# Will this change to a Trainium2 kernel pass its check?

The kernel runs 4 model parts in a row (deberta, fastc, griffin, zamba) on the 8 cores of one Trainium2 chip. It is written with Tile and Bass and kept as a source tree under src/, which a build step joins into one file. The check builds it, runs it in the instruction-level simulator with the race detector on, and compares the outputs with a reference. The source before the change passes.

## The change

~~~diff
--- a/src/common/exchange.py
+++ b/src/common/exchange.py
@@ -1,6 +1,7 @@
 from concourse import mybir
 from concourse.libnrt import PhysicalAddress, get_dma_mask_from_physical, logical_to_physical_core_id
-from src.common.kit import CORES, GROUPS
+CORES = 8
+GROUPS = [list(range(CORES))]
 ROOT_ENGINES = 2
 def route_to_root(arm):
     rank = arm.logical % CORES
@@ -10,27 +11,28 @@
     first = rank * ROOT_ENGINES
     mask = sum(1 << usable[(first + i) % len(usable)] for i in range(ROOT_ENGINES))
     return rank, PhysicalAddress.from_phys(root), mask
-class Exchange:
-    def __init__(self, kit):
-        self.kit = kit
-    def send(self, dst, src, *, root=None, **pattern):
-        reducing = "reduce" in pattern
-        outs = [dst] + ([root.buf] if root else [])
-        with self.kit.tc.collective(replica_groups=GROUPS, shared_outs=outs, shared_ins=[src] if reducing else [], sems=len(outs)) as cc:
-            inc = cc.remote_dma_broadcast_einops(dst, src, remote_sem=cc.sems[0], **pattern)
-            cc.wait_inc(cc.sems[0], inc, acquire=[dst], acquire_for_writing=[src] if reducing else [])
-            if root:
-                self.deliver(cc, cc.sems[1], root)
-    def to_root(self, root):
-        with self.kit.tc.collective(replica_groups=GROUPS, shared_outs=[root.buf], sems=1) as cc:
-            self.deliver(cc, cc.sems[0], root)
-    def deliver(self, cc, sem, root):
+class Part:
+    def __init__(self, buf, place, src=None):
+        self.buf, self.place, self.src = buf, place, src
+class Window:
+    def __init__(self, kit, dsts, root=None):
+        self.kit, self.dsts, self.root = kit, dsts, root
+        outs = dsts + ([root.buf] if root else [])
+        self.block = kit.tc.collective(replica_groups=GROUPS, shared_outs=outs, sems=len(outs))
+        self.cc = self.block.__enter__()
+    def post(self, i, src, **pattern):
+        cc, dst = self.cc, self.dsts[i]
+        inc = cc.remote_dma_broadcast_einops(dst, src, remote_sem=cc.sems[i], **pattern)
+        cc.wait_inc(cc.sems[i], inc, acquire=[dst])
+        return self
+    def deliver(self, src):
+        cc, root, sem = self.cc, self.root, self.cc.sems[len(self.dsts)]
         for arm in self.kit.tc.SwitchCoreId([mybir.EngineType.Pool]):
             rank, pa, mask = route_to_root(arm)
-            cc.remote_dma(root.place(rank), root.src, remote_sem=sem, pid=pa.pnc, routing_id=pa.rid, dma_engine_mask=mask)
+            cc.remote_dma(root.place(rank), src, remote_sem=sem, pid=pa.pnc, routing_id=pa.rid, dma_engine_mask=mask)
             if rank == 0:
                 cc.wait_inc(sem, CORES * ROOT_ENGINES, acquire=[root.buf])
-class Part:
-    def __init__(self, buf, place, src):
-        self.buf, self.place, self.src = buf, place, src
+        return self
+    def close(self):
+        self.block.__exit__(None, None, None)
 
--- a/src/common/export.py
+++ b/src/common/export.py
@@ -1,13 +1,12 @@
-from src.common.exchange import Part
-def rows(k, index, src):
-    n, f = src.shape
-    buf = k.nc.dram_tensor(f"root_out{index}", [8 * n, f], src.dtype)[:, :]
-    return Part(buf, lambda r: buf[r * n : (r + 1) * n, :], src)
-def columns(k, index, src):
-    p, a, f = src.shape
-    buf = k.nc.dram_tensor(f"root_out{index}", [a * p, 8 * f], src.dtype)[:, :]
-    parts = buf.rearrange("(a p) f -> p a f", p=p)
-    return Part(buf, lambda r: parts[:, :, r * f : (r + 1) * f], src)
+from src.common.exchange import CORES, Part
+from src.common.kit import BF
+def rows(k, index, n, f):
+    buf = k.nc.dram_tensor(f"root_out{index}", [CORES * n, f], BF)[:, :]
+    return Part(buf, lambda r: buf[r * n : (r + 1) * n, :])
+def columns(k, index, a, f):
+    buf = k.nc.dram_tensor(f"root_out{index}", [a * 128, CORES * f], BF)[:, :]
+    parts = buf.rearrange("(a p) f -> p a f", p=128)
+    return Part(buf, lambda r: parts[:, :, r * f : (r + 1) * f])
 def store(k, index, part):
     k.nc.sync.dma_start(out=k.outs[index][:, :], in_=part.buf, cond=k.pid < 1)
 
--- a/src/common/fold.py
+++ b/src/common/fold.py
@@ -1,7 +1,7 @@
-from src.common.kit import ALU, F32
+from src.common.kit import AF, ALU, F32
 def fold(k, out, raw, gain, n_k):
     for kt in range(n_k):
         t = k.sb("fold_t", [128, raw.shape[2]], F32)
-        k.nc.gpsimd.tensor_scalar(out=t[:], in0=raw[:, n_k + kt, :], scalar1=gain(n_k + kt), scalar2=1.0, op0=ALU.mult, op1=ALU.mult)
+        k.nc.scalar.activation(out=t[:], in_=raw[:, n_k + kt, :], func=AF.Copy, scale=gain(n_k + kt))
         k.nc.vector.scalar_tensor_tensor(out=out[:, kt, :], in0=raw[:, kt, :], scalar=gain(kt), in1=t[:], op0=ALU.mult, op1=ALU.add)
 
--- a/src/common/kit.py
+++ b/src/common/kit.py
@@ -1,8 +1,7 @@
 from concourse import bass, mybir
+from src.common.exchange import CORES, Window
 BF, F32 = mybir.dt.bfloat16, mybir.dt.float32
 AF, ALU = mybir.ActivationFunctionType, mybir.AluOpType
-CORES = 8
-GROUPS = [list(range(CORES))]
 ds = bass.ds
 class Kit:
     def __init__(self, tc, ins, outs):
@@ -10,13 +9,17 @@
         self.ins = {n: h[tuple(slice(None) for _ in h.shape)] for n, h in ins.items()}
         self.t = {}
         self.pid = self.nc.partition_id()
-        self.arena = self.stream = self.exchange = self.consts = None
+        self.arena = self.stream = self.window = None
     def sb(self, name, shape, dtype=BF):
         tile = self.arena.sb(name, shape, dtype)
         self.t[name] = tile
         return tile
     def ps(self, bank, shape, dtype=F32):
         return self.arena.ps(bank, shape, dtype)
+    def open(self, *dsts, root=None):
+        if self.window:
+            self.window.close()
+        self.window = Window(self, list(dsts), root)
     def __getitem__(self, name):
         return self.t[name]
 
--- /dev/null
+++ b/src/common/reduce.py
@@ -0,0 +1,5 @@
+from src.common.exchange import CORES
+from src.common.matmul import accumulate
+def add_up(k, ps, got):
+    accumulate(k.nc, ps, [(k["ident"][:], got[:, r, :]) for r in range(CORES)])
+
--- a/src/common/rms.py
+++ b/src/common/rms.py
@@ -1,7 +1,7 @@
 from src.common.arena import Span
 from src.common.kit import AF, BF, F32
 def spans(prefix, n, first, last):
-    return [Span(f"{prefix}_sq", 2 * n, first, last, copies=2), Span(f"{prefix}_ss", 4 * n, first, last), Span(f"{prefix}_ss8", 4 * n, first, last),
+    return [Span(f"{prefix}_sq", 2 * n, first, last, copies=2), Span(f"{prefix}_ss", 4 * n, first, last), 
             Span(f"{prefix}_rms", 4 * n, first, last), Span(f"{prefix}_rb", 4 * n, first, last)]
 def own_squares(k, prefix, bank, tiles):
     n = tiles[0].shape[1]
@@ -13,10 +13,6 @@
     row = k.sb(f"{prefix}_ss", [1, n], F32)
     k.nc.vector.tensor_copy(out=row[:], in_=ps[:1])
     return row
-def gather(k, prefix, row, root=None):
-    every = k.sb(f"{prefix}_ss8", [8, row.shape[1]], F32)
-    k.exchange.send(every[:], row[:], repeat="R p t -> S (R p) t", root=root)
-    return every
 def spread(k, prefix, bank, every, count, eps):
     n = every.shape[1]
     ps = k.ps(bank, [128, n], F32)
--- a/src/deberta/attention.py
+++ b/src/deberta/attention.py
@@ -5,7 +5,8 @@
 def run(k):
     sc, tr, mx = Banks(k, [0, 2], 2), Banks(k, [4, 5]), Banks(k, [6, 7])
     ps, out = None, k.sb("d_mix", [128, 2, Q])
-    k.nc.gpsimd.memset(out[64:128, 1, :], 0.0)
+    k.nc.vector.memset(out[64:128, 1, :], 0.0)
+    k.open(k.sb("d_mixr", [128, 2, 8, RUN])[:])
     for h in range(HPC):
         at = 64 * (h % 2)
         q, key = k[f"d_q{h // 2}"][at : at + 64], k[f"d_k{h // 2}"][at : at + 64]
@@ -19,6 +20,5 @@
         if h > 0:
             n = 128 if h == 1 else 64
             k.nc.vector.tensor_copy(out=out[:n, h // 2, ::-1], in_=ps[:n])
-    got = k.sb("d_mixr", [128, 2, 8, RUN])
-    k.exchange.send(got[:], out[:], rearrange="R p h (S t) -> S p h R t")
+    k.window.post(0, out[:], rearrange="R p h (S t) -> S p h R t")
 
--- a/src/fastc/attention.py
+++ b/src/fastc/attention.py
@@ -7,6 +7,7 @@
     nc = k.nc
     sc, tr, mx = Banks(k, [0, 2], 2), Banks(k, [4, 5]), Banks(k, [6, 7])
     out = k.sb("f_mix", [64, 8, WIN])
+    k.open(k.sb("f_mixr", [64, 8, WIN])[:])
     for half in range(2):
         pT = k.sb("sm_pT", [128, softmax.KT, HALF], BF)
         for qt in range(3):
@@ -21,6 +22,5 @@
     for dst, src in (((slice(1, 8), left), (slice(0, 7), slice(OWN - EDGE, OWN))), ((0, left), (7, slice(OWN - EDGE, OWN))),
                      ((slice(0, 7), right), (slice(1, 8), slice(0, EDGE))), ((7, right), (0, slice(0, EDGE)))):
         nc.gpsimd.tensor_copy(out=out[(slice(None), *dst)], in_=out[(slice(None), *src)])
-    got = k.sb("f_mixr", [64, 8, WIN])
-    k.exchange.send(got[:], out[:].rearrange("p s t -> p (s t)"), rearrange="R p (S t) -> S p R t")
+    k.window.post(0, out[:].rearrange("p s t -> p (s t)"), rearrange="R p (S t) -> S p R t")
 
--- a/src/fastc/plan.py
+++ b/src/fastc/plan.py
@@ -10,7 +10,7 @@
         s("f_n", D * 2, "f.ffn1", "f.end", copies=2), s("f_hT", KD * WIN * 2, "f.ffn1", "f.end", copies=2),
         s("f_hid1", KF * OWN * 2, "f.ffn1"), s("f_hid2", KF * OWN * 2, "f.ffn2"),
         s("f_xb1", D * 4, "d.end", "f.ffn1"), s("f_x1", D * 4, "f.ffn1", "f.out"), s("f_x1b", D * 4, "f.qkv", "f.out"),
-        s("f_hall", KD * TOKENS * 2, "f.qkv"), s("f_edge", D * 4, "f.ffn1", "f.out"),
+        s("f_hall", KD * TOKENS * 2, "f.ffn1", "f.qkv"), s("f_edge", D * 4, "f.ffn1", "f.out"),
         s("f_cs", 6 * 128 * 2, "d.in", "d.qkv", copies=2), s("f_C", TOKENS * 2, "d.qkv", "f.qkv"), s("f_S", TOKENS * 2, "d.qkv", "f.qkv"),
         s("f_sign", 8, "d.in", "d.qkv"), s("f_mask", 40, "d.in", "f.conv"), s("f_side", 8, "d.in", "f.conv"),
         s("f_perm", WIN * 2, "d.in", "f.conv"), s("f_diag", TAPS * KD * 256, "d.in", "f.conv"),
--- a/src/fastc/qkv.py
+++ b/src/fastc/qkv.py
@@ -4,22 +4,24 @@
 from src.common.matmul import accumulate
 from src.fastc.config import D, EDGE, EPS, HD, KD, OWN, TOKENS, WIN
 HALF = TOKENS // 2
+def expect(k, root):
+    k.t["f_edges"] = every = k.nc.dram_tensor("f_edges", [64, D], F32)
+    k.open(k.sb("f_hall", [128, KD, TOKENS])[:], every[:, :], root=root)
 def gather(k):
     nc, cols, x1 = k.nc, k["f_cols_"], k["f_x1"]
     n, hT = k.sb("f_n", [OWN, D]), k.sb("f_hT", [128, KD, OWN])
     mean, rstd = norms.layer_stats(k, x1[:OWN], EPS)
     norms.normalize(k, n[:], x1[:OWN], mean, rstd)
     norms.turn(k, Banks(k, [4, 5]), n[:], KD, norms.affine_evac(k, hT, lambda f: cols.at("g_a", f), lambda f: cols.at("b_a", f)))
-    hall = k.sb("f_hall", [128, KD, TOKENS])
-    k.exchange.send(hall[:], hT[:], repeat="R p k t -> S p k (R t)")
-def edges(k, root):
+    k.window.post(0, hT[:], repeat="R p k t -> S p k (R t)").deliver(k["y0"][:])
+def edges(k):
     nc, x1 = k.nc, k["f_x1"]
-    mine, every = k.sb("f_edge", [2 * EDGE, D], F32), nc.dram_tensor("f_edges", [64, D], F32)
-    nc.sync.dma_start(out=mine[:EDGE], in_=x1[:EDGE])
-    nc.sync.dma_start(out=mine[EDGE:], in_=x1[OWN - EDGE : OWN])
-    k.exchange.send(every[:, :], mine[:], repeat="R p f -> S (R p) f", root=root)
-    nc.sync.dma_start(out=x1[OWN : OWN + EDGE], in_=every[ds((k.pid + 7) % 8 * 8 + EDGE, EDGE), :])
-    nc.sync.dma_start(out=x1[OWN + EDGE : WIN], in_=every[ds((k.pid + 1) % 8 * 8, EDGE), :])
+    mine, every = k.sb("f_edge", [2 * EDGE, D], F32), k["f_edges"]
+    nc.gpsimd.dma_start(out=mine[:EDGE], in_=x1[:EDGE])
+    nc.gpsimd.dma_start(out=mine[EDGE:], in_=x1[OWN - EDGE : OWN])
+    k.window.post(1, mine[:], repeat="R p f -> S (R p) f")
+    nc.gpsimd.dma_start(out=x1[OWN : OWN + EDGE], in_=every[ds((k.pid + 7) % 8 * 8 + EDGE, EDGE), :])
+    nc.gpsimd.dma_start(out=x1[OWN + EDGE : WIN], in_=every[ds((k.pid + 1) % 8 * 8, EDGE), :])
     x1b = k.sb("f_x1b", [WIN, D], F32)
     nc.gpsimd.tensor_tensor(out=x1b[:], in0=x1[:WIN], in1=k["f_bo"][:WIN], op=ALU.add)
 def project(k):
@@ -43,8 +45,8 @@
         ps = banks.take([128, HD], F32)
         accumulate(nc, ps[:], [(hall[:, f, t * 128 : (t + 1) * 128], w[:, f, 256:320]) for f in range(KD)])
         nc.vector.tensor_tensor(out=va[:, t, :], in0=ps[:], in1=k["f_bv"][:], op=ALU.add)
-def run(k, root):
+def run(k):
     gather(k)
-    edges(k, root)
+    edges(k)
     project(k)
 
--- a/src/griffin/channels.py
+++ b/src/griffin/channels.py
@@ -1,7 +1,8 @@
 from src.griffin.config import EXT, KR, PART, TOKENS
-def gather(k, name, main, ext):
+def expect(k, name):
     every = k.sb(name, [128, KR, TOKENS])
-    k.exchange.send(every[:, :8, :], main[:], repeat="R p t -> S p R t")
-    k.exchange.send(every[:, 8:, :], ext[:EXT], repeat="R (g p) t -> S (R p) g t", sizes={"p": PART})
-    return every
+    k.open(every[:, :8, :], every[:, 8:, :])
+def post(k, main, ext):
+    k.window.post(0, main[:], repeat="R p t -> S p R t")
+    k.window.post(1, ext[:EXT], repeat="R (g p) t -> S (R p) g t", sizes={"p": PART})
 
--- a/src/griffin/inproj.py
+++ b/src/griffin/inproj.py
@@ -3,20 +3,22 @@
 from src.common.kit import AF, ALU, BF, F32, ds
 from src.common.matmul import accumulate
 from src.common.taps import convolve
+from src.griffin import channels
 from src.griffin.config import BLOCK, EPS, EXT, KB, MAIN, OWN, PAD, TOKENS
-def gather(k, root):
+def expect(k, root):
+    k.open(*(k.sb(name, [128, KB, 768])[:] for name in ("g_h", "g_raw")), root=root)
+def gather(k):
     nc, y1 = k.nc, k["y1"]
     sq, ss = k.sb("f_n5", [OWN, BLOCK], F32), k.sb("ln_mv", [128, 2], F32)
     nc.scalar.activation(out=sq[:], in_=y1[:], func=AF.Square, accum_out=ss[:OWN, 0:1])
     rstd = norms.rstd_of(k, ss[:OWN, 0:1], OWN, EPS, 1.0 / BLOCK)
     yn = k.sb("g_yn", [OWN, BLOCK])
     nc.vector.tensor_scalar(out=yn[:], in0=y1[:], scalar1=rstd, scalar2=None, op0=ALU.mult)
-    for name, src, dst in (("g_ynT", yn, "g_h"), ("g_y1T", y1, "g_raw")):
+    for i, (name, src) in enumerate((("g_ynT", yn), ("g_y1T", y1))):
         t = k.sb(name, [128, KB, OWN])
         norms.turn(k, Banks(k, [4, 5]), src[:], KB, lambda f, ps: nc.vector.tensor_copy(out=t[:, f, :], in_=ps))
-        k.exchange.send(k.sb(dst, [128, KB, 768])[:], t[:], repeat="R p k t -> S p k (R t)", root=root if src is y1 else None)
-    x = k.sb("g_x", [128, TOKENS])
-    nc.gpsimd.tensor_copy(out=x[:], in_=k["g_raw"][:, ds(k.pid % 4, 1), :TOKENS].rearrange("p a t -> p (a t)"))
+        k.window.post(i, t[:], repeat="R p k t -> S p k (R t)")
+    k.window.deliver(y1[:])
 def project(k):
     nc, cols, wf, h = k.nc, k["g_cols_"], k["g_wf"], k["g_h"]
     banks = Banks(k, [0, 1, 2, 3])
@@ -43,7 +45,12 @@
         uc = k.sb("g_uc", [128, TOKENS])
         nc.vector.tensor_copy(out=uc[:n], in_=ps[:n])
         k["g_ucs"].append(uc)
-def run(k, root):
-    gather(k, root)
+def residual(k):
+    k.nc.vector.tensor_copy(out=k.sb("g_x", [128, TOKENS])[:], in_=k["g_raw"][:, ds(k.pid % 4, 1), :TOKENS].rearrange("p a t -> p (a t)"))
+def run(k):
+    gather(k)
+    channels.expect(k, "g_uall")
     project(k)
+    channels.post(k, *k["g_ucs"])
+    residual(k)
 
--- a/src/griffin/mlp.py
+++ b/src/griffin/mlp.py
@@ -2,6 +2,7 @@
 from src.common.arena import Banks
 from src.common.kit import AF, ALU, BF, F32
 from src.common.matmul import accumulate
+from src.common.reduce import add_up
 from src.griffin.config import D, EPS, HID, KD, MH, TOKENS
 def hidden(k):
     nc, w, hall = k.nc, k.stream.get("g_gu"), k["g_hall"]
@@ -14,7 +15,7 @@
     rb = None
     for m in range(MH):
         ps = product(m * 128)
-        rb = rb or rms.spread(k, "g", 5, k["g_every"], D, EPS)
+        rb = rb or rms.spread(k, "g", 5, k["g_ss8"], D, EPS)
         t, gl, glr = k.sb("g_t", [128, TOKENS], F32), k.sb("g_gl", [128, TOKENS], F32), k.sb("g_glr", [128, TOKENS], F32)
         nc.vector.tensor_tensor(out=t[:], in0=ps[:], in1=rb[:], op=ALU.mult)
         nc.scalar.activation(out=gl[:], in_=t[:], func=AF.Gelu_apprx_tanh)
@@ -31,10 +32,11 @@
             nc.scalar.copy(out=part[:, f, :], in_=ps[:])
         else:
             nc.vector.tensor_copy(out=part[:, f, :], in_=ps[:])
-    red = k.sb("g_red", [128, TOKENS])
-    k.exchange.send(red[:], part[:], reduce="R p S t -> S p t", op=ALU.add)
-    y2T = k.sb("y2T", [128, TOKENS])
-    nc.vector.tensor_tensor(out=y2T[:], in0=k["g_x1"][:], in1=red[:], op=ALU.add)
+    k.window.post(0, part[:], rearrange="R p S t -> S p R t")
+def finish(k):
+    ps, y2T = k.ps(0, [128, TOKENS], F32), k.sb("y2T", [128, TOKENS])
+    add_up(k, ps[:], k["g_got"])
+    k.nc.vector.tensor_tensor(out=y2T[:], in0=ps[:], in1=k["g_x1"][:], op=ALU.add)
 def rows(k):
     ps, out = k.ps(6, [128, 4, 128], BF), k.sb("g_rows", [128, 4, 128])
     for a in range(4):
@@ -42,6 +44,7 @@
     k.nc.vector.tensor_copy(out=out[:], in_=ps[:])
     return out
 def run(k):
+    k.open(k.sb("g_got", [128, KD, TOKENS])[:])
     hidden(k)
     down(k)
 
--- a/src/griffin/output.py
+++ b/src/griffin/output.py
@@ -1,17 +1,16 @@
 from src.common import rms
 from src.common.kit import ALU, F32
 from src.common.matmul import accumulate
-from src.griffin.channels import gather
 from src.griffin.config import KD, KR, TOKENS
 def run(k):
     nc, cols, w = k.nc, k["g_cols_"], k.stream.get("g_wo")
-    every = gather(k, "g_tall", *k["g_tss"])
+    every = k["g_tall"]
+    k.open(k.sb("g_hall", [128, KD, TOKENS])[:], k.sb("g_ss8", [8, TOKENS], F32)[:])
     ps = k.ps(3, [128, TOKENS], F32)
     accumulate(nc, ps[:], [(w[:, c, :], every[:, c, :]) for c in range(KR)])
     x1, x1g = k.sb("g_x1", [128, TOKENS], F32), k.sb("g_x1g", [128, TOKENS])
     nc.vector.scalar_tensor_tensor(out=x1[:], in0=ps[:], scalar=cols.at("b_o"), in1=k["g_x"][:], op0=ALU.add, op1=ALU.add)
     nc.vector.tensor_scalar(out=x1g[:], in0=x1[:], scalar1=cols.at("g_m"), scalar2=None, op0=ALU.mult)
-    hall = k.sb("g_hall", [128, KD, TOKENS])
-    k.exchange.send(hall[:], x1g[:], repeat="R p t -> S p R t")
-    k.t["g_every"] = rms.gather(k, "g", rms.own_squares(k, "g", 4, [x1[:]]))
+    k.window.post(0, x1g[:], repeat="R p t -> S p R t")
+    k.window.post(1, rms.own_squares(k, "g", 4, [x1[:]])[:], repeat="R p t -> S (R p) t")
 
--- a/src/griffin/plan.py
+++ b/src/griffin/plan.py
@@ -8,14 +8,14 @@
     s = Span
     out = [
         s("g_yn", BLOCK * 2, "g.in"), s("g_ynT", KB * OWN * 2, "g.in"), s("g_y1T", KB * OWN * 2, "g.in"),
-        s("g_h", KB * 768 * 2, "g.in", "g.proj"), s("g_raw", KB * 768 * 2, "g.in", "g.proj"), s("g_x", ROW, "g.proj", "g.out"),
+        s("g_h", KB * 768 * 2, "f.ffn2", "g.proj"), s("g_raw", KB * 768 * 2, "f.ffn2", "g.proj"), s("g_x", ROW, "g.proj", "g.out"),
         s("g_wf", KB * 2 * CH * 2, "f.ffn2", "g.proj"), s("g_diag", TAPS * 256, "f.ffn2", "g.proj"), s("g_diag_e", TAPS * 64, "f.ffn2", "g.proj"),
         s("g_hc", 8, "f.ffn2", "g.scan"), s("g_hb", 16, "f.ffn2", "g.scan"),
         s("g_side", ROW, "g.proj", "g.scan", copies=2), s("g_u", (TOKENS + PAD) * 2, "g.proj", copies=2), s("g_uc", ROW, "g.proj", "g.scan", copies=2),
-        s("g_uall", KR * ROW, "g.gate"), s("g_ts", ROW, "g.scan", "g.out", copies=2), s("g_tall", KR * ROW, "g.out"),
-        s("g_x1", 2 * ROW, "g.out", "g.end"), s("g_x1g", ROW, "g.out", "g.mlp"), s("g_hall", KD * ROW, "g.mlp"),
+        s("g_uall", KR * ROW, "g.proj", "g.gate"), s("g_ts", ROW, "g.scan", "g.out", copies=2), s("g_tall", KR * ROW, "g.gate", "g.out"),
+        s("g_x1", 2 * ROW, "g.out", "g.end"), s("g_x1g", ROW, "g.out", "g.mlp"), s("g_hall", KD * ROW, "g.out", "g.mlp"), s("g_ss8", 2 * ROW, "g.out", "g.mlp"), s("g_got", KD * ROW, "g.mlp", "g.end"),
         s("g_t", 2 * ROW, "g.mlp", copies=2), s("g_gl", 2 * ROW, "g.mlp", copies=2), s("g_glr", 2 * ROW, "g.mlp", copies=3), s("g_hid", MH * ROW, "g.mlp", "g.down"),
-        s("g_part", KD * ROW, "g.down"), s("g_red", ROW, "g.down", "g.end"), s("y2T", ROW, "g.end", "z.in"), s("g_rows", ROW, "g.end"),
+        s("g_part", KD * ROW, "g.down"), s("y2T", ROW, "g.end", "z.in"), s("g_rows", ROW, "g.end"),
     ]
     out += [s("g_" + n, 2 * ROW, "g.gate", "g.scan", copies=2) for n in ("thr", "thi", "keep", "q", "iu", "trail")]
     out += Columns.spans("g_cols", 25, "d.in", "d.qkv", "g.end")
--- a/src/griffin/recurrent.py
+++ b/src/griffin/recurrent.py
@@ -1,12 +1,12 @@
 from src.common.arena import Banks
 from src.common.kit import AF, ALU, F32
 from src.common.matmul import accumulate
-from src.griffin.channels import gather
+from src.griffin import channels
 from src.griffin.config import EXT, KR, MAIN, TOKENS
 TINY = 1e-30
 def gates(k):
     nc, hb, w = k.nc, k["g_hb"], k.stream.get("g_ri")
-    every = gather(k, "g_uall", *k["g_ucs"])
+    every = k["g_uall"]
     banks = Banks(k, [0, 1, 2])
     out = {n: [k.sb("g_" + n, [128, TOKENS], F32) for _ in range(2)] for n in ("thr", "thi")}
     def half_tanh(dst, src, bias):
@@ -37,5 +37,7 @@
         outs.append(ts)
     k.t["g_tss"] = outs
 def run(k):
+    channels.expect(k, "g_tall")
     scan(k, gates(k))
+    channels.post(k, *k["g_tss"])
 
--- a/src/schedule.py
+++ b/src/schedule.py
@@ -1,7 +1,6 @@
 from contextlib import ExitStack
 from src.common import consts, export
 from src.common.arena import Arena
-from src.common.exchange import Exchange
 from src.common.kit import ALU, Kit, ds
 from src.common.stream import RING_BYTES, Stream
 from src.deberta import attention as d_attention
@@ -37,38 +36,48 @@
 def deberta(k):
     d_inputs.turn_x(k)
     d_qkv.run(k)
+    d_attention.run(k)
     f_inputs.build(k)
     k["g_cols_"].build(k, 6)
     k["z_cols_"].build(k, 6)
-    d_attention.run(k)
     d_output.run(k)
     d_mlp.run(k)
 def fastc(k):
+    y0 = export.rows(k, 0, 96, 768)
+    f_qkv.expect(k, y0)
     f_ffn.first(k)
-    y0 = export.rows(k, 0, k["y0"][:])
-    f_qkv.run(k, y0)
+    f_qkv.run(k)
+    f_attention.run(k)
     export.store(k, 0, y0)
-    f_attention.run(k)
     f_output.run(k)
     f_conv.run(k)
     f_ffn.second(k)
     f_tail.run(k)
 def griffin(k):
-    y1 = export.rows(k, 1, k["y1"][:])
-    g_inproj.run(k, y1)
+    y1 = export.rows(k, 1, 96, 512)
+    g_inproj.expect(k, y1)
+    g_inproj.run(k)
+    g_recurrent.run(k)
     export.store(k, 1, y1)
-    g_recurrent.run(k)
     g_output.run(k)
     g_mlp.run(k)
 def zamba(k):
-    y2 = export.columns(k, 2, g_mlp.rows(k)[:])
-    z_inproj.gather(k, y2)
+    y2 = export.columns(k, 2, 4, 128)
+    z_inproj.expect(k, y2)
+    g_mlp.finish(k)
+    z_inproj.gather(k)
+    k.window.deliver(g_mlp.rows(k)[:])
+    z_inproj.project(k)
+    z_inproj.residual(k)
+    z_inproj.convolution(k)
+    z_output.expect(k)
+    z_ssd.run(k)
     export.store(k, 2, y2)
-    z_inproj.project(k)
-    z_inproj.convolution(k)
-    z_ssd.run(k)
-    y3 = export.columns(k, 3, z_output.run(k)[:])
-    k.exchange.to_root(y3)
+    z_output.squares(k)
+    z_output.project(k)
+    y3 = export.columns(k, 3, 2, 256)
+    k.open(root=y3)
+    k.window.deliver(z_output.finish(k)[:]).close()
     export.store(k, 3, y3)
 def run(tc, ins, outs):
     k = Kit(tc, ins, outs)
@@ -76,7 +85,7 @@
     with ExitStack() as stack:
         spans = consts.spans(STAGES[0], STAGES[-1]) + d_plan.spans() + f_plan.spans() + g_plan.spans() + z_plan.spans()
         k.arena = Arena(tc, stack, spans, STAGES, RING_BYTES)
-        k.stream, k.exchange = Stream(k), Exchange(k)
+        k.stream = Stream(k)
         k.stream.add(d_plan.loads(k.ins) + f_plan.loads(k.ins) + g_plan.loads(k.ins) + z_plan.loads(k))
         consts.build(k)
         d_inputs.load(k)
--- a/src/zamba/inproj.py
+++ b/src/zamba/inproj.py
@@ -4,17 +4,18 @@
 from src.common.matmul import accumulate
 from src.common.taps import convolve
 from src.zamba.config import BLOCK, CH, EPS, HEADS, KB, PAD, STATE, TILES, TOKENS
-def gather(k, root):
+def expect(k, root):
+    k.open(k.sb("z_h", [128, KB, TOKENS])[:], k.sb("z_ss8", [8, TOKENS], F32)[:], root=root)
+def gather(k):
     own = k["y2T"][:, :TOKENS]
-    h = k.sb("z_h", [128, KB, TOKENS])
-    k.exchange.send(h[:], own, repeat="R p t -> S p R t")
-    k.t["z_every"] = rms.gather(k, "z", rms.own_squares(k, "z", 7, [own]), root)
-    x = k.sb("z_x", [128, 2, TOKENS])
-    k.nc.gpsimd.tensor_copy(out=x[:], in_=h[:, ds((k.pid % 4) * 2, 2), :])
+    k.window.post(0, own, repeat="R p t -> S p R t")
+    k.window.post(1, rms.own_squares(k, "z", 7, [own])[:], repeat="R p t -> S (R p) t")
+def residual(k):
+    k.nc.vector.tensor_copy(out=k.sb("z_x", [128, 2, TOKENS])[:], in_=k["z_h"][:, ds((k.pid % 4) * 2, 2), :])
 def project(k):
     nc, wf, h = k.nc, k["z_wf"], k["z_h"]
     banks = Banks(k, [0, 1, 2, 3])
-    rb = rms.spread(k, "z", 6, k["z_every"], BLOCK, EPS)
+    rb = rms.spread(k, "z", 6, k["z_ss8"], BLOCK, EPS)
     gz, u = k.sb("z_gz", [128, HEADS, TOKENS]), k.sb("z_u", [128, TILES, TOKENS + PAD + 1])
     nc.gpsimd.memset(u[:, :, :PAD], 0.0)
     def product(at, n):
--- a/src/zamba/output.py
+++ b/src/zamba/output.py
@@ -2,9 +2,10 @@
 from src.common.arena import Banks
 from src.common.kit import ALU, BF, F32
 from src.common.matmul import accumulate
+from src.common.reduce import add_up
 from src.zamba.config import EPS, FT, HEADS, INNER, TOKENS
 def squares(k):
-    k.t["zo_every"] = rms.gather(k, "zo", rms.own_squares(k, "zo", 6, [m[:] for m in k["z_mgs"]]))
+    k.window.post(1, rms.own_squares(k, "zo", 6, [m[:] for m in k["z_mgs"]])[:], repeat="R p t -> S (R p) t")
 def project(k):
     nc, mo = k.nc, k["z_mo"]
     banks, part = Banks(k, [0, 1, 2, 3]), k.sb("z_part", [128, FT, TOKENS])
@@ -16,13 +17,14 @@
             nc.scalar.copy(out=part[:, f, :], in_=ps[:])
         else:
             nc.vector.tensor_copy(out=part[:, f, :], in_=ps[:])
-    red = k.sb("z_red", [128, 2, TOKENS])
-    k.exchange.send(red[:], part[:], reduce="R p (S j) t -> S p j t", op=ALU.add)
+    k.window.post(0, part[:].rearrange("p f t -> p (f t)"), rearrange="R p (S n) -> S p R n")
 def finish(k):
-    nc, rb = k.nc, rms.spread(k, "zo", 7, k["zo_every"], INNER, EPS)
+    nc, rb = k.nc, rms.spread(k, "zo", 7, k["zo_ss8"], INNER, EPS)
+    red = k.ps(0, [128, 2 * TOKENS], F32)
+    add_up(k, red[:], k["z_got"])
     t, y3T = k.sb("z_yt", [128, 2, TOKENS], F32), k.sb("y3T", [128, 2, TOKENS])
     for j in range(2):
-        nc.vector.tensor_tensor(out=t[:, j, :], in0=k["z_red"][:, j, :], in1=rb[:], op=ALU.mult)
+        nc.vector.tensor_tensor(out=t[:, j, :], in0=red[:, j * TOKENS : (j + 1) * TOKENS], in1=rb[:], op=ALU.mult)
         nc.vector.tensor_tensor(out=y3T[:, j, :], in0=t[:, j, :], in1=k["z_x"][:, j, :], op=ALU.add)
     ps, out = k.ps(4, [128, 2, 256], BF), k.sb("z_rows", [128, 2, 256])
     for a in range(2):
@@ -30,8 +32,6 @@
             nc.tensor.transpose(ps[:, a, j * 128 : (j + 1) * 128], y3T[:, j, a * 128 : (a + 1) * 128], k["ident"][:])
     nc.vector.tensor_copy(out=out[:], in_=ps[:])
     return out
-def run(k):
-    squares(k)
-    project(k)
-    return finish(k)
+def expect(k):
+    k.open(k.sb("z_got", [128, 8, 2 * TOKENS])[:], k.sb("zo_ss8", [8, TOKENS], F32)[:])
 
--- a/src/zamba/plan.py
+++ b/src/zamba/plan.py
@@ -9,14 +9,14 @@
 def spans():
     s = Span
     out = [
-        s("z_h", KB * ROW, "z.in", "z.proj"), s("z_x", 2 * ROW, "z.proj", "z.end"), s("z_wf", KB * COLS * 2, "g.gate", "z.proj"), s("fold_t", 2 * 320 * 2, "f.ffn2", "z.proj", copies=2),
+        s("z_h", KB * ROW, "g.end", "z.proj"), s("z_ss8", 2 * ROW, "g.end", "z.proj"), s("z_x", 2 * ROW, "z.proj", "z.end"), s("z_wf", KB * COLS * 2, "g.gate", "z.proj"), s("fold_t", 2 * 320 * 2, "f.ffn2", "z.proj", copies=2),
         s("z_diag", TAPS * TILES * 256, "g.gate", "z.conv"), s("z_mask", 384 * 4, "g.gate", "z.ssd"), s("z_sel", HEADS * 512, "g.gate", "z.ssd"), s("z_one", 4 * TOKENS, "g.gate", "z.ssd"),
         s("z_negA", 4, "g.gate", "z.ssd"), s("z_skip", 4 * HEADS, "d.in", "z.ssd"), s("z_skip16", 2 * HEADS, "d.in", "z.ssd"),
         s("z_gz", HEADS * ROW, "z.proj", "z.ssd"), s("z_t", 2 * ROW, "z.proj", copies=3), s("z_u", TILES * (TOKENS + PAD + 1) * 2, "z.proj", "z.conv"),
         s("z_uc", TILES * ROW, "z.conv", "z.ssd"), s("z_dt", 2 * ROW, "z.proj", "z.ssd", copies=3), s("z_run", 64, "z.ssd"),
         s("z_G", 384 * 4, "z.ssd"), s("z_diff", 384 * 4, "z.ssd", copies=2), s("z_fade", 384 * 4, "z.ssd", copies=2), s("z_link", 384 * 2, "z.ssd", copies=2),
         s("z_vd", 2 * HEADS * 256, "z.ssd"), s("z_mg", 2 * ROW, "z.ssd", copies=5), s("z_mo", HEADS * ROW, "z.ssd", "z.out"),
-        s("z_part", FT * ROW, "z.out"), s("z_red", 2 * ROW, "z.out", "z.end"), s("z_yt", 4 * ROW, "z.end"), s("y3T", 2 * ROW, "z.end"), s("z_rows", 2 * ROW, "z.end"),
+        s("z_part", FT * ROW, "z.out"), s("z_got", 16 * ROW, "z.ssd", "z.end"), s("zo_ss8", 2 * ROW, "z.ssd", "z.end"), s("z_yt", 4 * ROW, "z.end"), s("y3T", 2 * ROW, "z.end"), s("z_rows", 2 * ROW, "z.end"),
     ]
     out += Columns.spans("z_cols", 16 + TAPS * TILES + HEADS + 2, "d.in", "d.qkv", "z.end")
     return out + rms.spans("z", TOKENS, "z.in", "z.conv") + rms.spans("zo", TOKENS, "z.ssd", "z.end")
~~~

## Review

The diff reorders the calls in src/schedule.py: d_attention.run now precedes f_inputs.build and the builds of g_cols_ and z_cols_, and windows open earlier than their posts. Which order of stages, loads and builds does src/schedule.py hold before the change, and where do stage names for the Span lifetimes come from?

~~~text
$ cat -n src/schedule.py | sed -n '1,80p'
1	from contextlib import ExitStack
2	from src.common import consts, export
3	from src.common.arena import Arena
4	from src.common.exchange import Exchange
5	from src.common.kit import ALU, Kit, ds
6	from src.common.stream import RING_BYTES, Stream
7	from src.deberta import attention as d_attention
8	from src.deberta import inputs as d_inputs
9	from src.deberta import mlp as d_mlp
10	from src.deberta import output as d_output
11	from src.deberta import plan as d_plan
12	from src.deberta import qkv as d_qkv
13	from src.deberta.config import STAGES as D_STAGES
14	from src.fastc import attention as f_attention
15	from src.fastc import conv as f_conv
16	from src.fastc import ffn as f_ffn
17	from src.fastc import inputs as f_inputs
18	from src.fastc import output as f_output
19	from src.fastc import plan as f_plan
20	from src.fastc import qkv as f_qkv
21	from src.fastc import tail as f_tail
22	from src.fastc.config import STAGES as F_STAGES
23	from src.griffin import inproj as g_inproj
24	from src.griffin import inputs as g_inputs
25	from src.griffin import mlp as g_mlp
26	from src.griffin import output as g_output
27	from src.griffin import plan as g_plan
28	from src.griffin import recurrent as g_recurrent
29	from src.griffin.config import STAGES as G_STAGES
30	from src.zamba import inproj as z_inproj
31	from src.zamba import inputs as z_inputs
32	from src.zamba import output as z_output
33	from src.zamba import plan as z_plan
34	from src.zamba import ssd as z_ssd
35	from src.zamba.config import STAGES as Z_STAGES
36	STAGES = D_STAGES + F_STAGES + G_STAGES + Z_STAGES
37	def deberta(k):
38	    d_inputs.turn_x(k)
39	    d_qkv.run(k)
40	    f_inputs.build(k)
41	    k["g_cols_"].build(k, 6)
42	    k["z_cols_"].build(k, 6)
43	    d_attention.run(k)
44	    d_output.run(k)
45	    d_mlp.run(k)
46	def fastc(k):
47	    f_ffn.first(k)
48	    y0 = export.rows(k, 0, k["y0"][:])
49	    f_qkv.run(k, y0)
50	    export.store(k, 0, y0)
51	    f_attention.run(k)
52	    f_output.run(k)
53	    f_conv.run(k)
54	    f_ffn.second(k)
55	    f_tail.run(k)
56	def griffin(k):
57	    y1 = export.rows(k, 1, k["y1"][:])
58	    g_inproj.run(k, y1)
59	    export.store(k, 1, y1)
60	    g_recurrent.run(k)
61	    g_output.run(k)
62	    g_mlp.run(k)
63	def zamba(k):
64	    y2 = export.columns(k, 2, g_mlp.rows(k)[:])
65	    z_inproj.gather(k, y2)
66	    export.store(k, 2, y2)
67	    z_inproj.project(k)
68	    z_inproj.convolution(k)
69	    z_ssd.run(k)
70	    y3 = export.columns(k, 3, z_output.run(k)[:])
71	    k.exchange.to_root(y3)
72	    export.store(k, 3, y3)
73	def run(tc, ins, outs):
74	    k = Kit(tc, ins, outs)
75	    k.add, k.ds = ALU.add, ds
76	    with ExitStack() as stack:
77	        spans = consts.spans(STAGES[0], STAGES[-1]) + d_plan.spans() + f_plan.spans() + g_plan.spans() + z_plan.spans()
78	        k.arena = Arena(tc, stack, spans, STAGES, RING_BYTES)
79	        k.stream, k.exchange = Stream(k), Exchange(k)
80	        k.stream.add(d_plan.loads(k.ins) + f_plan.loads(k.ins) + g_plan.loads(k.ins) + z_plan.loads(k))
~~~

The lines show that f_inputs.build and the builds of g_cols_ and z_cols_ ran before d_attention.run at lines 40 to 43, and the diff puts them after it, while f_cs and the Columns spans in the diff name d.qkv. How does Arena, imported at line 3, place Span lifetimes, and does its sb call order slot reuse?

~~~text
$ cat -n src/common/arena.py | sed -n '1,80p'
1	from concourse import bass
2	SBUF_BYTES = 190 * 1024
3	BANK_BYTES = 2048
4	BANKS = 8
5	ALIGN = 32
6	class Span:
7	    def __init__(self, name, nbytes, first, last=None, copies=1):
8	        self.name, self.first, self.last, self.copies = name, first, last or first, copies
9	        self.nbytes = -(-nbytes // ALIGN) * ALIGN
10	def lay_out(spans, stages, base):
11	    at = {s: i for i, s in enumerate(stages)}
12	    named = {}
13	    for s in spans:
14	        one = named.setdefault(s.name, (s.nbytes, s.copies, []))
15	        assert one[:2] == (s.nbytes, s.copies) and at[s.first] <= at[s.last], s.name
16	        one[2].append((at[s.first], at[s.last]))
17	    placed, plan = [], {}
18	    def weight(item):
19	        _, (nbytes, copies, lives) = item
20	        return -sum(b - a for a, b in lives), -nbytes * copies
21	    for name, (nbytes, copies, lives) in sorted(named.items(), key=weight):
22	        size = nbytes * copies
23	        busy = sorted((o, o + n) for o, n, other in placed if any(x <= b and a <= y for a, b in lives for x, y in other))
24	        off = base
25	        for lo, hi in busy:
26	            if off + size <= lo:
27	                break
28	            off = max(off, hi)
29	        assert off + size <= SBUF_BYTES, f"{name}: {off + size} bytes of {SBUF_BYTES}"
30	        placed.append((off, size, lives))
31	        plan[name] = (off, nbytes, copies)
32	    return plan
33	class Arena:
34	    def __init__(self, tc, stack, spans, stages, base):
35	        self.plan = lay_out(spans, stages, base)
36	        self.turn = {}
37	        self.sbuf = stack.enter_context(tc.tile_pool(name="arena", bufs=1))
38	        self.psum = stack.enter_context(tc.tile_pool(name="banks", bufs=1, space=bass.MemoryType.PSUM))
39	    def sb(self, name, shape, dtype):
40	        off, nbytes, copies = self.plan[name]
41	        i = self.turn.get(name, 0)
42	        self.turn[name] = i + 1
43	        return self.sbuf.tile(shape, dtype, name=f"{name}_{i}", tag=f"{name}_{i}", offset=off + nbytes * (i % copies))
44	    def at(self, name, off, shape, dtype):
45	        return self.sbuf.tile(shape, dtype, name=name, tag=name, offset=off)
46	    def ps(self, bank, shape, dtype):
47	        i = self.turn["bank"] = self.turn.get("bank", 0) + 1
48	        return self.psum.tile(shape, dtype, name=f"ps{i}", tag=f"ps{i}", offset=bank * BANK_BYTES)
49	class Banks:
50	    def __init__(self, kit, banks, width=1):
51	        self.kit, self.banks, self.width, self.i = kit, banks, width, 0
52	    def take(self, shape, dtype):
53	        bank = self.banks[self.i % len(self.banks)]
54	        self.i += 1
55	        return self.kit.ps(bank, shape, dtype)
~~~

Arena.lay_out at lines 19 to 31 gives two span names the same bytes only if their lifetimes by stage do not meet, and sb at lines 39 to 43 makes a new fixed-offset tile for each call. The diff moves f_inputs.build behind d_attention.run. Which tiles does src/fastc/plan.py keep only up to d.qkv, and which stage do the attention tiles claim?

~~~text
$ cat -n src/fastc/plan.py | sed -n '1,45p'
1	from src.common import norms, softmax, vectors
2	from src.common.arena import Span
3	from src.common.columns import Columns, row, rows_of
4	from src.common.stream import Load
5	from src.fastc.config import D, FF, HD, KD, KF, OWN, TAPS, TOKENS, WIN
6	ADDS = {"bf1": "b_f1down", "bo": "b_o", "bpw2": "b_pw2", "bf2": "b_f2down", "gout": "g_out", "bout": "b_out"}
7	def spans():
8	    s = Span
9	    out = [
10	        s("f_n", D * 2, "f.ffn1", "f.end", copies=2), s("f_hT", KD * WIN * 2, "f.ffn1", "f.end", copies=2),
11	        s("f_hid1", KF * OWN * 2, "f.ffn1"), s("f_hid2", KF * OWN * 2, "f.ffn2"),
12	        s("f_xb1", D * 4, "d.end", "f.ffn1"), s("f_x1", D * 4, "f.ffn1", "f.out"), s("f_x1b", D * 4, "f.qkv", "f.out"),
13	        s("f_hall", KD * TOKENS * 2, "f.qkv"), s("f_edge", D * 4, "f.ffn1", "f.out"),
14	        s("f_cs", 6 * 128 * 2, "d.in", "d.qkv", copies=2), s("f_C", TOKENS * 2, "d.qkv", "f.qkv"), s("f_S", TOKENS * 2, "d.qkv", "f.qkv"),
15	        s("f_sign", 8, "d.in", "d.qkv"), s("f_mask", 40, "d.in", "f.conv"), s("f_side", 8, "d.in", "f.conv"),
16	        s("f_perm", WIN * 2, "d.in", "f.conv"), s("f_diag", TAPS * KD * 256, "d.in", "f.conv"),
17	        s("f_rot", 384 * 4, "f.qkv", copies=4), s("f_qT", TOKENS * 2, "f.qkv", "f.attn"), s("f_kT", TOKENS * 2, "f.qkv", "f.attn"),
18	        s("f_va", 6 * HD * 2, "f.qkv", "f.attn"), s("f_mix", 8 * WIN * 2, "f.attn", "f.out"), s("f_mixr", 8 * WIN * 2, "f.attn", "f.out"),
19	        s("f_x2", D * 4, "f.out", "f.ffn2"), s("f_x2b", D * 4, "f.out", "f.ffn2"), s("f_sig", KD * WIN * 4, "f.conv"), s("f_uT", KD * WIN * 2, "f.conv"),
20	        s("f_sT", KD * OWN * 2, "f.conv"), s("f_cv", D * 4, "f.conv"), s("f_x3", D * 4, "f.conv", "f.end"), s("f_x3b", D * 4, "f.conv", "f.end"),
21	        s("f_x4", D * 4, "f.end"), s("f_n5", D * 4, "f.end", copies=2), s("y1", D * 2, "f.end", "g.in"), s("f_bv", HD * 2, "d.in", "f.qkv"),
22	    ]
23	    out += vectors.spans("f", {n: D for n in ADDS}, "d.in", "f.end")
24	    out += Columns.spans("f_cols", 118, "d.in", "d.qkv", "f.end")
25	    return out + softmax.spans("f.attn", "f.attn", 384) + norms.spans("f.ffn1", "f.end")
26	def columns(ins):
27	    def v(name):
28	        return ins["fastc_" + name]
29	    def swap(x):
30	        return x[32:64], x[0:32]
31	    entries = [(n, rows_of(v(n))) for n in ("g_f1", "b_f1", "b_f1up", "g_a", "b_a", "g_c", "b_c", "b_pw1", "g_dw", "b_dw", "g_f2", "b_f2", "b_f2up")]
32	    entries.append(("taps", [(0, v("taps").rearrange("j (f w) -> (j f) w", w=128))]))
33	    entries += [("bqk", row(v("b_q"), v("b_k"))), ("bsw", row(*swap(v("b_q")), *swap(v("b_k"))))]
34	    return Columns("f_cols", entries)
35	def loads(ins):
36	    every = slice(None)
37	    def tiles(name):
38	        return ins["fastc_" + name].rearrange("(k p) n -> p k n", p=128)
39	    def whole(name, shape, src):
40	        return Load(name, shape, [((every,) * len(shape), src)])
41	    def ffn(i):
42	        up, down = tiles(f"w_f{i}up"), tiles(f"w_f{i}down")
43	        out = [whole(f"f_up{i}{c}", [128, KD, 1024], up[:, :, c * 1024 : (c + 1) * 1024]) for c in range(FF // 1024)]
44	        return out + [whole(f"f_dn{i}{c}", [128, 8, D], down[:, c * 8 : (c + 1) * 8, :]) for c in range(KF // 8)]
45	    wq, wk, wv = tiles("w_q"), tiles("w_k"), tiles("w_v")
~~~

Which tiles does src/fastc/inputs.py read and write in build, and on which engines?

~~~text
$ cat -n src/fastc/inputs.py | sed -n '1,60p'
1	from src.common import vectors
2	from src.common.kit import ALU, BF, F32, ds
3	from src.fastc.config import EDGE, KD, OWN, TAPS, WIN
4	from src.fastc.plan import ADDS, columns
5	def load(k):
6	    nc, ins = k.nc, k.ins
7	    k.t["f_cols_"] = cols = columns(ins)
8	    cols.load(k, nc.sync)
9	    vectors.load(k, "f", {n: ins["fastc_" + v] for n, v in ADDS.items()} | {"bv": ins["fastc_b_v"]}, nc.sync)
10	    for name in ("cos", "sin"):
11	        raw = k.sb("f_cs", [128, 6, 128])
12	        k.t["f_" + name] = raw
13	        for b in range(4):
14	            nc.sync.dma_start(out=raw[:, :, 32 * b : 32 * b + 32], in_=ins["fastc_" + name].rearrange("(a p) e -> p a e", p=128))
15	    sign = k.sb("f_sign", [128, 2], F32)
16	    for q, (c, s) in enumerate(((0.125, -0.125), (0.125, 0.125), (1.0, -1.0), (1.0, 1.0))):
17	        nc.gpsimd.memset(sign[32 * q : 32 * q + 32, 0:1], c)
18	        nc.gpsimd.memset(sign[32 * q : 32 * q + 32, 1:2], s)
19	    mask, side = k.sb("f_mask", [128, 10], F32), k.sb("f_side", [128, 2], F32)
20	    nc.gpsimd.memset(mask[:], 1.0)
21	    nc.gpsimd.memset(mask[:, 0:1], 0.0)
22	    nc.gpsimd.memset(mask[:, 9:10], 0.0)
23	    nc.gpsimd.tensor_copy(out=side[:, 0:1], in_=mask[:, ds(k.pid, 1)])
24	    nc.gpsimd.tensor_copy(out=side[:, 1:2], in_=mask[:, ds(k.pid + 2, 1)])
25	    window_order(k)
26	def window_order(k):
27	    nc, perm = k.nc, k.sb("f_perm", [WIN, WIN])
28	    nc.gpsimd.memset(perm[:], 0.0)
29	    for rows, first in ((OWN, EDGE), (EDGE, 0), (EDGE, OWN + EDGE)):
30	        row0 = 0 if rows == OWN else (OWN if first == 0 else OWN + EDGE)
31	        cols = perm[:, first : first + rows]
32	        nc.gpsimd.affine_select(out=cols, in_=cols, pattern=[[1, rows]], compare_op=ALU.not_equal, fill=1.0, base=row0, channel_multiplier=-1)
33	def build(k):
34	    nc, cols = k.nc, k["f_cols_"]
35	    cols.build(k, 1)
36	    for i, name in enumerate(("cos", "sin")):
37	        ps = k.ps(2 + i, [128, 768], BF)
38	        for a in range(6):
39	            nc.tensor.transpose(ps[:, a * 128 : (a + 1) * 128], k["f_" + name][:, a, :], k["ident"][:])
40	        out = k.sb("f_C" if i == 0 else "f_S", [128, 768])
41	        nc.vector.tensor_scalar(out=out[:], in0=ps[:], scalar1=k["f_sign"][:, i : i + 1], scalar2=None, op0=ALU.mult)
42	    diag = k.sb("f_diag", [128, TAPS, KD, 128])
43	    for j in range(TAPS):
44	        for f in range(KD):
45	            nc.gpsimd.tensor_scalar(out=diag[:, j, f, :], in0=k["ident"][:], scalar1=cols.at("taps", j * KD + f), scalar2=1.0, op0=ALU.mult, op1=ALU.mult)
~~~

In src/fastc/plan.py, line 14 limits f_cs and line 15 limits f_sign to d.in through d.qkv; src/fastc/inputs.py reads both in build, at lines 39 and 41, after line 35 calls cols.build. src/fastc/plan.py imports src.common.columns. Which tiles does Columns.build read, how long do their spans live, and which tile persists?

~~~text
$ cat -n src/common/columns.py | sed -n '1,50p'
1	from src.common.arena import Span
2	from src.common.kit import BF, F32
3	class Columns:
4	    def __init__(self, name, entries):
5	        self.name, self.entries, self.where, n = name, entries, {}, 0
6	        for key, pieces in entries:
7	            rows = pieces[0][1].shape[0]
8	            self.where[key] = (n, rows, max(c + ap.shape[1] for c, ap in pieces))
9	            n += rows
10	        assert n <= 128, (name, n)
11	        self.n = n
12	    @staticmethod
13	    def spans(name, n, build_first, build_last, last):
14	        return [Span(name + "_rows", 256, build_first, build_last), Span(name, 4 * n, build_first, last)]
15	    def load(self, k, queue):
16	        rows = k.sb(self.name + "_rows", [self.n, 128], BF)
17	        if any(w < 128 for _, _, w in self.where.values()):
18	            k.nc.gpsimd.memset(rows[:], 0.0)
19	        for key, pieces in self.entries:
20	            r, n, _ = self.where[key]
21	            for c, ap in pieces:
22	                queue.dma_start(out=rows[r : r + n, c : c + ap.shape[1]], in_=ap)
23	        self.rows = rows
24	    def build(self, k, bank):
25	        turned = k.ps(bank, [128, self.n], BF)
26	        k.nc.tensor.transpose(turned[:], self.rows[:], k["ident"][: self.n, : self.n])
27	        self.cols = k.sb(self.name, [128, self.n], F32)
28	        k.nc.vector.tensor_copy(out=self.cols[:], in_=turned[:])
29	    def at(self, key, i=0, part=slice(None)):
30	        r, n, w = self.where[key]
31	        assert i < n
32	        c = self.cols[:w, r + i : r + i + 1]
33	        return c if part == slice(None) else self.cols[part, r + i : r + i + 1]
34	    def all(self, key):
35	        r, n, w = self.where[key]
36	        return self.cols[:w, r : r + n]
37	def rows_of(ap, width=128):
38	    return [(0, ap.rearrange("(r w) -> r w", w=width))]
39	def row(*parts):
40	    out, c = [], 0
41	    for v in parts:
42	        out.append((c, v.unsqueeze(0)))
43	        c += v.shape[0]
44	    return out
~~~

Lines 14 and 15 of src/fastc/plan.py end f_cs and f_sign at d.qkv, and build in src/fastc/inputs.py reads them at lines 39 and 41. d_attention.run now stands ahead of that build. Which tiles does the deberta plan start at the stage after d.qkv, and with how many bytes?

~~~text
$ cat -n src/deberta/plan.py | sed -n '1,60p'
1	from src.common import norms, softmax, vectors
2	from src.common.arena import Span
3	from src.common.columns import Columns, row, rows_of
4	from src.common.stream import Load
5	from src.deberta.config import D, FF, HPC, KD, KF, Q, RUN, TOKENS, WID
6	ADDS = {"bv": "b_v", "bo": "b_o", "ga": "g_a", "ba": "b_a", "bdown": "b_down", "gm": "g_m", "bm": "b_m"}
7	def spans():
8	    out = [
9	        Span("d_x", KD * D * 2, "d.in", "d.qkv"), Span("d_xT", KD * TOKENS * 2, "d.in", "d.qkv"), Span("d_xq", KD * Q * 2, "d.in", "d.qkv"),
10	        Span("d_xown", D * 2, "d.in", "d.out"), Span("d_xb", D * 4, "d.in", "d.out"),
11	        Span("d_kT", TOKENS * 2, "d.qkv", "d.attn", copies=2), Span("d_qT", Q * 2, "d.qkv", "d.attn", copies=2),
12	        Span("d_va", 6 * WID * 2, "d.qkv", "d.attn"), Span("d_bias", 3 * HPC * TOKENS * 2, "d.in", "d.attn"),
13	        Span("d_mix", 2 * Q * 2, "d.attn", "d.out"), Span("d_mixr", 8 * 2 * RUN * 2, "d.attn", "d.out"),
14	        Span("d_y", D * 4, "d.out", "d.out"), Span("d_n", D * 2, "d.out", "d.mlp"), Span("d_hT", KD * 96 * 2, "d.out", "d.mlp"),
15	        Span("d_x1", D * 4, "d.out", "d.end", copies=2), Span("d_hid", KF * 96 * 2, "d.mlp", "d.mlp"),
16	        Span("d_y2", D * 4, "d.end", "d.end"), Span("d_n2", D * 4, "d.end", "d.end", copies=2), Span("y0", D * 2, "d.end", "f.ffn1"),
17	    ]
18	    out += vectors.spans("d", {n: WID if n == "bv" else D for n in ADDS}, "d.in", "d.end")
19	    out += Columns.spans("d_cols", 4 + 2 * KD + KF, "d.in", "d.qkv", "d.mlp")
20	    return out + softmax.spans("d.attn", "d.attn", Q) + norms.spans("d.out", "d.end")
21	def columns(ins):
22	    entries = [(f"{n}{i}", row(ins["deberta_b_" + n[1]][lo:hi])) for n in ("bq", "bk") for i, (lo, hi) in enumerate(((0, 128), (128, 192)))]
23	    entries += [("ga", rows_of(ins["deberta_g_a"])), ("ba", rows_of(ins["deberta_b_a"])), ("bup", rows_of(ins["deberta_b_up"]))]
24	    return Columns("d_cols", entries)
25	def loads(ins):
26	    def tiles(ap):
27	        return ap.rearrange("(k p) n -> p k n", p=128)
28	    every = slice(None)
29	    qkv = [((every, every, slice(i * WID, (i + 1) * WID)), tiles(ins["deberta_w_" + n])) for i, n in enumerate("qkv")]
30	    wo = ins["deberta_w_o"].rearrange("(g r) n -> r g n", r=WID)
31	    up, down = tiles(ins["deberta_w_up"]), tiles(ins["deberta_w_down"])
32	    out = [
33	        Load("d_qkv", [128, KD, 3 * WID], qkv),
34	        Load("d_wo", [128, 8, D], [((every, slice(0, 4)), wo[0:128]), ((slice(0, 64), slice(4, 8)), wo[128:192])]),
35	    ]
36	    out += [Load(f"d_up{i}", [128, KD, 1024], [((every, every, every), up[:, :, i * 1024 : (i + 1) * 1024])]) for i in range(FF // 1024)]
37	    return out + [Load(f"d_down{i}", [128, 8, D], [((every, every, every), down[:, i * 8 : (i + 1) * 8, :])]) for i in range(KF // 8)]
~~~

The lines show g_cols_ and z_cols_ row tiles of 256 bytes and f_cs end at d.qkv, while src/deberta/plan.py starts d_mix, d_mixr and softmax tiles at d.attn, so build may read bytes already handed on. How does the tile library treat a fixed-offset tile that overlaps one still used later: wait, refusal or overwrite?

~~~text
$ grep -rnE 'overlap|deadlock|Deadlock|released|release_tile|def release' lib/concourse/tile.py
(library or docs, not printed)
~~~

src/deberta/plan.py line 20 puts softmax.spans at d.attn, and src/fastc/plan.py line 25 does so at f.attn. Which tiles and byte sizes does softmax.spans claim, and on which engines are they first written?

~~~text
$ cat -n src/common/softmax.py | sed -n '1,50p'
1	from concourse import mybir
2	from src.common.arena import Span
3	from src.common.kit import AF, ALU, BF, F32
4	KEYS, KT, QT = 768, 6, 128
5	HUGE = 3.0e38
6	def spans(first, last, queries):
7	    return [
8	        Span("sm_s", KEYS * 4, first, last, copies=3),
9	        Span("sm_p", KEYS * 2, first, last, copies=3),
10	        Span("sm_max", 4, first, last, copies=4), Span("sm_sum", 4, first, last, copies=4),
11	        Span("sm_pT", KT * queries * 2, first, last, copies=2),
12	    ]
13	def scores(k, banks, q, key):
14	    ps = banks.take([128, 1024], F32)
15	    for lo, hi in ((0, 512), (512, KEYS)):
16	        k.nc.tensor.matmul(ps[:, lo:hi], lhsT=q, rhs=key[:, lo:hi], start=True, stop=True)
17	    return ps[:, :KEYS]
18	def weigh_biased(k, raw, bias):
19	    s, top = k.sb("sm_s", [128, KEYS], F32), k.sb("sm_max", [128, 1], F32)
20	    k.nc.vector.tensor_tensor_reduce(out=s[:], in0=raw, in1=bias, scale=1.0, scalar=-HUGE, op0=ALU.add, op1=ALU.max, accum_out=top[:])
21	    k.nc.vector.tensor_scalar(out=top[:], in0=top[:], scalar1=-1.0, scalar2=None, op0=ALU.mult)
22	    return normalized(k, s[:], top)
23	def weigh(k, s):
24	    top = k.sb("sm_max", [128, 1], F32)
25	    k.nc.vector.reduce_max(out=top[:], in_=s, axis=mybir.AxisListType.X, negate=True)
26	    return normalized(k, s, top)
27	def normalized(k, s, neg_max):
28	    p, total = k.sb("sm_p", [128, KEYS], BF), k.sb("sm_sum", [128, 1], F32)
29	    k.nc.scalar.activation(out=p[:], in_=s, func=AF.Exp, bias=neg_max[:], scale=1.0, accum_out=total[:])
30	    k.nc.vector.reciprocal(out=total[:], in_=total[:])
31	    k.nc.vector.tensor_scalar(out=p[:], in0=p[:], scalar1=total[:], scalar2=None, op0=ALU.mult)
32	    return p
33	def turn_weights(k, banks, p, pT, qt, on_act):
34	    ps = banks.take([128, KT, QT], BF)
35	    for kt in range(KT):
36	        k.nc.tensor.transpose(ps[:, kt, :], p[:, kt * 128 : (kt + 1) * 128], k["ident"][:])
37	    dst = pT[:, :, qt * QT : (qt + 1) * QT]
38	    if on_act:
39	        k.nc.scalar.copy(out=dst, in_=ps[:])
40	    else:
41	        k.nc.vector.tensor_copy(out=dst, in_=ps[:])
42	def mix(k, ps, values, pT, cols):
43	    for kt in range(KT):
44	        k.nc.tensor.matmul(ps, lhsT=values(kt), rhs=pT[:, kt, cols], start=kt == 0, stop=kt == KT - 1)
~~~

The library matches give no rule yet on overlap by offset. Softmax claims 2, 3 or 4 copies per tile name, written by vector and scalar. What do the docs say of a tile placed by offset over one still read later?

~~~text
$ grep -rnE 'offset=|overlapping (tile|slot)|same (bytes|address)|releas.*tile|tile.*releas|waits? for.*(slot|releas)' docs
(library or docs, not printed)
~~~

The f_cs, f_sign and row tiles end at d.qkv while sm_s, sm_p, sm_pT, d_mix and d_mixr start at d.attn, by the plan lines and src/common/softmax.py lines 8 to 11. Which constants and remaining Span calls fix the sizes and stages from which Arena.lay_out works out whether their bytes meet?

~~~text
$ grep -rnE '\[Span\(|Span\(f"|^[ ,A-Z0-9_]*(STAGES|RING_BYTES|HPC|RUN|TOKENS|WIN|TAPS|TILES|COLS|PART|BLOCK|KD|HEADS)[ ,A-Z0-9_]* = ' src
src/griffin/config.py:1:TOKENS, D, BLOCK, WIDTH, FF = 512, 1024, 512, 1280, 3072
src/griffin/config.py:3:CH, MAIN, EXT, PART = 160, 128, 32, 16
src/griffin/config.py:4:KB, KR, KD = BLOCK // 128, WIDTH // 128, D // 128
src/griffin/config.py:7:TAPS, PAD = 4, 3
src/griffin/config.py:9:STAGES = ["g.in", "g.proj", "g.gate", "g.scan", "g.out", "g.mlp", "g.down", "g.end"]
src/deberta/config.py:1:TOKENS, D, FF, HEADS, HD = 768, 768, 3072, 12, 64
src/deberta/config.py:3:RUN = 48
src/deberta/config.py:4:HPC = 3
src/deberta/config.py:7:KD, KF = D // 128, FF // 128
src/deberta/config.py:10:STAGES = ["d.in", "d.qkv", "d.attn", "d.out", "d.mlp", "d.end"]
src/deberta/qkv.py:5:PARTS = ((0, 128), (128, 64))
src/schedule.py:36:STAGES = D_STAGES + F_STAGES + G_STAGES + Z_STAGES
src/common/stream.py:4:RING_BYTES = SLOT_BYTES * SLOTS
src/common/rms.py:4:    return [Span(f"{prefix}_sq", 2 * n, first, last, copies=2), Span(f"{prefix}_ss", 4 * n, first, last), Span(f"{prefix}_ss8", 4 * n, first, last),
src/common/rms.py:5:            Span(f"{prefix}_rms", 4 * n, first, last), Span(f"{prefix}_rb", 4 * n, first, last)]
src/common/consts.py:5:    return [Span("ident", 256, first, last), Span("ident32", 512, first, last), Span("ones", 256, first, last), Span("neghalf", 4, first, last), Span("ones8", 512, first, last)] + [Span(f"eps{e}", 4, first, last) for e in EPS]
src/common/vectors.py:3:    return [Span(f"{prefix}_{name}", 2 * n, first, last) for name, n in sizes.items()]
src/common/columns.py:14:        return [Span(name + "_rows", 256, build_first, build_last), Span(name, 4 * n, build_first, last)]
src/common/norms.py:5:    return [Span("ln_stats", 48, first, last, copies=2), Span("ln_mv", 8, first, last, copies=2), Span("ln_rstd", 4, first, last, copies=2)]
src/fastc/config.py:1:TOKENS, D, FF, HEADS, HD = 768, 512, 2048, 8, 64
src/fastc/config.py:2:OWN, EDGE, TAPS = 96, 4, 9
src/fastc/config.py:3:WIN = OWN + 2 * EDGE
src/fastc/config.py:4:KD, KF = D // 128, FF // 128
src/fastc/config.py:6:STAGES = ["f.ffn1", "f.qkv", "f.attn", "f.out", "f.conv", "f.ffn2", "f.end"]
src/zamba/config.py:1:TOKENS, D, BLOCK, INNER, STATE = 256, 2048, 1024, 4096, 128
src/zamba/config.py:2:HEADS, HD = 4, 128
src/zamba/config.py:5:TILES = HEADS + 2
src/zamba/config.py:6:COLS = 2 * CH + 2 * STATE + HEADS
src/zamba/config.py:8:TAPS, PAD = 4, 3
src/zamba/config.py:10:STAGES = ["z.in", "z.proj", "z.conv", "z.ssd", "z.out", "z.end"]
src/zamba/ssd.py:4:BLOCKS = ((0, 0, 256), (1, 256, 128))
~~~

The printed constants give KD 6 and HPC 3 for deberta, KD 4 for fastc. The docs matches pointed to docs/trainium-docs/programming-models/02-tile.md lines 48 to 62, where the first write of a tile placed by offset waits for the last use of the tiles written before it on the same bytes. What happens there when the older tile is read after the newer tile's first write?

~~~text
$ cat -n docs/trainium-docs/programming-models/02-tile.md | sed -n '46,67p'
(library or docs, not printed)
~~~

Docs answer: the first write of a newer tile waits for the last use of each tile written before it on the same bytes. From one offset H above d_bias, worked sizes put f_cols_rows near H+33024 and sm_p, 4608 bytes, also there. Do the lines after g_cols in src/griffin/plan.py add spans at d.in or d.qkv?

~~~text
$ cat -n src/griffin/plan.py | sed -n '1,40p'
1	from src.common import rms
2	from src.common.arena import Span
3	from src.common.columns import Columns, row, rows_of
4	from src.common.stream import Load
5	from src.griffin.config import BLOCK, CH, D, HID, KB, KD, KR, MAIN, MH, OWN, PAD, PART, TAPS, TOKENS
6	ROW = TOKENS * 2
7	def spans():
8	    s = Span
9	    out = [
10	        s("g_yn", BLOCK * 2, "g.in"), s("g_ynT", KB * OWN * 2, "g.in"), s("g_y1T", KB * OWN * 2, "g.in"),
11	        s("g_h", KB * 768 * 2, "g.in", "g.proj"), s("g_raw", KB * 768 * 2, "g.in", "g.proj"), s("g_x", ROW, "g.proj", "g.out"),
12	        s("g_wf", KB * 2 * CH * 2, "f.ffn2", "g.proj"), s("g_diag", TAPS * 256, "f.ffn2", "g.proj"), s("g_diag_e", TAPS * 64, "f.ffn2", "g.proj"),
13	        s("g_hc", 8, "f.ffn2", "g.scan"), s("g_hb", 16, "f.ffn2", "g.scan"),
14	        s("g_side", ROW, "g.proj", "g.scan", copies=2), s("g_u", (TOKENS + PAD) * 2, "g.proj", copies=2), s("g_uc", ROW, "g.proj", "g.scan", copies=2),
15	        s("g_uall", KR * ROW, "g.gate"), s("g_ts", ROW, "g.scan", "g.out", copies=2), s("g_tall", KR * ROW, "g.out"),
16	        s("g_x1", 2 * ROW, "g.out", "g.end"), s("g_x1g", ROW, "g.out", "g.mlp"), s("g_hall", KD * ROW, "g.mlp"),
17	        s("g_t", 2 * ROW, "g.mlp", copies=2), s("g_gl", 2 * ROW, "g.mlp", copies=2), s("g_glr", 2 * ROW, "g.mlp", copies=3), s("g_hid", MH * ROW, "g.mlp", "g.down"),
18	        s("g_part", KD * ROW, "g.down"), s("g_red", ROW, "g.down", "g.end"), s("y2T", ROW, "g.end", "z.in"), s("g_rows", ROW, "g.end"),
19	    ]
20	    out += [s("g_" + n, 2 * ROW, "g.gate", "g.scan", copies=2) for n in ("thr", "thi", "keep", "q", "iu", "trail")]
21	    out += Columns.spans("g_cols", 25, "d.in", "d.qkv", "g.end")
22	    return out + rms.spans("g", TOKENS, "g.out", "g.mlp")
23	def columns(ins):
24	    def v(name):
25	        return ins["griffin_" + name]
26	    entries = [("g_a", rows_of(v("g_a"))), ("taps", [(0, v("taps")[:, :MAIN])]), ("taps_e", [(0, v("taps")[:, MAIN:])])]
27	    entries += [(n, row(v(n)[:MAIN])) for n in ("b_y", "b_u", "b_r", "b_i", "rate", "b_o", "g_m")]
28	    entries += [(n + m + "_e", row(v("b_" + n)[MAIN:], v("b_" + m)[MAIN:])) for n, m in ("yu", "ri")]
29	    return Columns("g_cols", entries + [("rate_e", row(v("rate")[MAIN:]))])
30	def loads(ins):
31	    every = slice(None)
32	    def w(name):
33	        return ins["griffin_" + name]
34	    def tiles(name):
35	        return w(name).rearrange("(k p) n -> p k n", p=128)
36	    def channels(name, cols, at):
37	        src, n = w(name)[:, cols], cols.stop - cols.start
38	        main = src.rearrange("(r c) n -> c r n", c=CH)[:MAIN]
39	        out = [((every, slice(0, 8), slice(at, at + n)), main)]
40	        for r in range(8):
~~~

src/griffin/plan.py line 21 ends g_cols_rows at d.qkv, the same call adds g_cols from d.in to g.end, and lines 10 to 22 add no further d.in or d.qkv tile. The sizes therefore likely leave row tiles and sm_p copy 0 on shared bytes, while the builds now follow d_attention.run. Does the check stop on this cycle of waits?

## Verdict

1. The diff moves f_inputs.build and the g_cols_ and z_cols_ builds behind d_attention.run. Of their inputs, f_cs, f_sign and the row tiles end at d.qkv (src/fastc/plan.py:14-15, src/common/columns.py:14, src/griffin/plan.py:21). Before, src/schedule.py:40-43 read them ahead of attention.
2. Arena.lay_out lets d.attn tiles share those bytes. Let H be the likely end of d_bias. d_x 9216, d_xT 9216, d_xq 4608 (Q likely 384), d_kT 3072, f_cs 3072, d_va 2304 and d_qT 1536 sum to H+33024. The f, g and z row tiles follow, 256 bytes each. d_mix and d_mixr take H to H+3072, sm_s runs to H+12288, sm_pT to H+21504. The remaining gaps, 1536 and 3072, are too small for sm_p (4608), so sm_p starts at H+33024, on the rows.
3. Tile makes the first write of sm_p wait for the rows' last use, columns.py:26. That transpose writes bank 1 for f_cols, under the two-bank score tiles from bank 0 (softmax.py:14, Banks [0, 2]), so it waits for their reads into sm_s. With three sm_s copies, a fourth sm_s tile needs an earlier exponential, which writes sm_p (softmax.py:29). The waits close a cycle, likely refused at build.
4. Still open: the early windows and their remote writes, add_up's PSUM banks, and the later layouts. Exact base offsets were not printed. The cycle weighs most.

Forecast: deadlock.

## The check

~~~text
tile_stack_deberta_fastc_griffin_zamba.py: 48 modules, 1487 lines
E   concourse.bass_interp.DeadlockException: Deadlock detected!
E   Tile ps31_563 (needed by I-564, InstMatmult from src/common/softmax.py:16) is waiting for a slot of tag 'ps31' (without tag= or offset=, a tile's tag is its name) of pool 'banks' (bufs=1); live tiles on the bytes of that tag's free slots: ps27_523.
E   Tile sm_s_3_526 (needed by I-528, InstCustomDveAnt from src/common/softmax.py:20) is waiting for a slot of tag 'sm_s_3' (without tag= or offset=, a tile's tag is its name) of pool 'arena' (bufs=1); live tiles on the bytes of that tag's free slots: sm_s_0_458.
E   Tile ps33_591 (needed by I-592, InstMatmult from src/common/softmax.py:16) is waiting for a slot of tag 'ps33' (without tag= or offset=, a tile's tag is its name) of pool 'banks' (bufs=1); live tiles on the bytes of that tag's free slots: ps29_543.
E   Tile sm_max_4_547 (needed by I-548, InstCustomDveAnt from src/common/softmax.py:20) is waiting for a slot of tag 'sm_max_4' (without tag= or offset=, a tile's tag is its name) of pool 'arena' (bufs=1); live tiles on the bytes of that tag's free slots: sm_max_0_459.
E   Tile sm_p_0_462 (needed by I-464, InstActivation from src/common/softmax.py:29) is waiting for a slot of tag 'sm_p_0' (without tag= or offset=, a tile's tag is its name) of pool 'arena' (bufs=1); live tiles on the bytes of that tag's free slots: f_cols_rows_0_180, g_cols_rows_0_252, z_cols_rows_0_269.
E   Tile z_one_0_3290 (needed by I-3291, InstMemset from src/zamba/inputs.py:25) is waiting for a slot of tag 'z_one_0' (without tag= or offset=, a tile's tag is its name) of pool 'arena' (bufs=1); live tiles on the bytes of that tag's free slots: f_bf2_0_207, f_gout_0_209.
E   Tile w_f_up10_1046 (needed by I-1047, InstDMACopy from src/common/stream.py:23) is waiting for a slot of tag 'w_f_up10' (without tag= or offset=, a tile's tag is its name) of pool 'arena' (bufs=1); live tiles on the bytes of that tag's free slots: w_d_wo_153.
E   Tile w_f_up11_1090 (needed by I-1091, InstDMACopy from src/common/stream.py:23) is waiting for a slot of tag 'w_f_up11' (without tag= or offset=, a tile's tag is its name) of pool 'arena' (bufs=1); live tiles on the bytes of that tag's free slots: w_d_up0_170.
E   Tile w_f_dn10_1133 (needed by I-1134, InstDMACopy from src/common/stream.py:23) is waiting for a slot of tag 'w_f_dn10' (without tag= or offset=, a tile's tag is its name) of pool 'arena' (bufs=1); live tiles on the bytes of that tag's free slots: w_d_up1_172.
E   Tile w_f_dn11_1143 (needed by I-1144, InstDMACopy from src/common/stream.py:23) is waiting for a slot of tag 'w_f_dn11' (without tag= or offset=, a tile's tag is its name) of pool 'arena' (bufs=1); live tiles on the bytes of that tag's free slots: w_d_up2_174.
E   Tile w_f_qkv_1761 (needed by I-1762, InstDMACopy from src/common/stream.py:23) is waiting for a slot of tag 'w_f_qkv' (without tag= or offset=, a tile's tag is its name) of pool 'arena' (bufs=1); live tiles on the bytes of that tag's free slots: w_d_down0_176.
E   Tile w_f_wo_1978 (needed by I-1979, InstDMACopy from src/common/stream.py:23) is waiting for a slot of tag 'w_f_wo' (without tag= or offset=, a tile's tag is its name) of pool 'arena' (bufs=1); live tiles on the bytes of that tag's free slots: w_d_down1_178.
E   Tile w_f_pw1_1992 (needed by I-1993, InstDMACopy from src/common/stream.py:23) is waiting for a slot of tag 'w_f_pw1' (without tag= or offset=, a tile's tag is its name) of pool 'arena' (bufs=1); live tiles on the bytes of that tag's free slots: w_d_down2_984.
E   If tiles on the same bytes must be live at the same time, give one of them other bytes, for example with offset= or a larger ring window.
Core 0 deadlocked waiting for tile slot ps31_563 (space=PSUM, bytes=524288, tag=Some("ps31_banks_105")) in I-564
Core 0 deadlocked waiting for tile slot sm_s_3_526 (space=SB, bytes=393216, tag=Some("sm_s_3_arena_102")) in I-528
Core 0 deadlocked waiting for tile slot ps33_591 (space=PSUM, bytes=524288, tag=Some("ps33_banks_105")) in I-592
Core 0 deadlocked waiting for tile slot sm_max_4_547 (space=SB, bytes=4096, tag=Some("sm_max_4_arena_102")) in I-548
Core 0 deadlocked waiting for tile slot sm_p_0_462 (space=SB, bytes=196608, tag=Some("sm_p_0_arena_102")) in I-464
Core 0 deadlocked waiting for tile slot z_one_0_3290 (space=SB, bytes=131072, tag=Some("z_one_0_arena_102")) in I-3291
Core 0 deadlocked waiting for tile slot w_f_up10_1046 (space=SB, bytes=1048576, tag=Some("w_f_up10_arena_102")) in I-1047
Core 0 deadlocked waiting for tile slot w_f_up11_1090 (space=SB, bytes=1048576, tag=Some("w_f_up11_arena_102")) in I-1091
Core 0 deadlocked waiting for tile slot w_f_dn10_1133 (space=SB, bytes=1048576, tag=Some("w_f_dn10_arena_102")) in I-1134
Core 0 deadlocked waiting for tile slot w_f_dn11_1143 (space=SB, bytes=1048576, tag=Some("w_f_dn11_arena_102")) in I-1144
Core 0 deadlocked waiting for tile slot w_f_qkv_1761 (space=SB, bytes=327680, tag=Some("w_f_qkv_arena_102")) in I-1762
Core 0 deadlocked waiting for tile slot w_f_qkv_1761 (space=SB, bytes=327680, tag=Some("w_f_qkv_arena_102")) in I-1763
Core 0 deadlocked waiting for tile slot w_f_qkv_1761 (space=SB, bytes=327680, tag=Some("w_f_qkv_arena_102")) in I-1764
Core 0 deadlocked waiting for tile slot w_f_qkv_1761 (space=SB, bytes=327680, tag=Some("w_f_qkv_arena_102")) in I-1765
Core 0 deadlocked waiting for tile slot w_f_qkv_1761 (space=SB, bytes=327680, tag=Some("w_f_qkv_arena_102")) in I-1766
Core 0 deadlocked waiting for tile slot w_f_qkv_1761 (space=SB, bytes=327680, tag=Some("w_f_qkv_arena_102")) in I-1767
Core 0 deadlocked waiting for tile slot w_f_qkv_1761 (space=SB, bytes=327680, tag=Some("w_f_qkv_arena_102")) in I-1768
Core 0 deadlocked waiting for tile slot w_f_wo_1978 (space=SB, bytes=1048576, tag=Some("w_f_wo_arena_102")) in I-1979
Core 0 deadlocked waiting for tile slot w_f_pw1_1992 (space=SB, bytes=1048576, tag=Some("w_f_pw1_arena_102")) in I-1993
(cores stuck: [0]; every core's waits and its program are in check.log)
1 failed
~~~

## Finding the cause

The check stopped at the build in Tile's scheduler: sm_p_0 waits on bytes held by f_cols_rows, g_cols_rows and z_cols_rows, as forecast. The moved builds also read f_cs and f_sign. Which lines of the whole source name d.qkv as a last stage, so that each tile read by a moved build can be found?

~~~text
$ grep -rnE '"d\.qkv"' src
src/griffin/plan.py:21:    out += Columns.spans("g_cols", 25, "d.in", "d.qkv", "g.end")
src/deberta/config.py:10:STAGES = ["d.in", "d.qkv", "d.attn", "d.out", "d.mlp", "d.end"]
src/deberta/plan.py:9:        Span("d_x", KD * D * 2, "d.in", "d.qkv"), Span("d_xT", KD * TOKENS * 2, "d.in", "d.qkv"), Span("d_xq", KD * Q * 2, "d.in", "d.qkv"),
src/deberta/plan.py:11:        Span("d_kT", TOKENS * 2, "d.qkv", "d.attn", copies=2), Span("d_qT", Q * 2, "d.qkv", "d.attn", copies=2),
src/deberta/plan.py:12:        Span("d_va", 6 * WID * 2, "d.qkv", "d.attn"), Span("d_bias", 3 * HPC * TOKENS * 2, "d.in", "d.attn"),
src/deberta/plan.py:19:    out += Columns.spans("d_cols", 4 + 2 * KD + KF, "d.in", "d.qkv", "d.mlp")
src/fastc/plan.py:14:        s("f_cs", 6 * 128 * 2, "d.in", "d.qkv", copies=2), s("f_C", TOKENS * 2, "d.qkv", "f.qkv"), s("f_S", TOKENS * 2, "d.qkv", "f.qkv"),
src/fastc/plan.py:15:        s("f_sign", 8, "d.in", "d.qkv"), s("f_mask", 40, "d.in", "f.conv"), s("f_side", 8, "d.in", "f.conv"),
src/fastc/plan.py:24:    out += Columns.spans("f_cols", 118, "d.in", "d.qkv", "f.end")
src/zamba/plan.py:21:    out += Columns.spans("z_cols", 16 + TAPS * TILES + HEADS + 2, "d.in", "d.qkv", "z.end")
~~~

The message names the three row tiles and the score tiles; the diff puts d_mix, d_mixr and an opened window ahead of the moved builds. Which tiles, banks and engines does the changed d_attention.run use, and do any of them also lie on what the builds read or write?

~~~text
$ cat -n src/deberta/attention.py | sed -n '1,24p'
1	from src.common import softmax
2	from src.common.arena import Banks
3	from src.common.kit import BF, F32
4	from src.deberta.config import HPC, Q, RUN
5	def run(k):
6	    sc, tr, mx = Banks(k, [0, 2], 2), Banks(k, [4, 5]), Banks(k, [6, 7])
7	    ps, out = None, k.sb("d_mix", [128, 2, Q])
8	    k.nc.vector.memset(out[64:128, 1, :], 0.0)
9	    k.open(k.sb("d_mixr", [128, 2, 8, RUN])[:])
10	    for h in range(HPC):
11	        at = 64 * (h % 2)
12	        q, key = k[f"d_q{h // 2}"][at : at + 64], k[f"d_k{h // 2}"][at : at + 64]
13	        pT = k.sb("sm_pT", [128, softmax.KT, Q], BF)
14	        for qt in range(3):
15	            raw = softmax.scores(k, sc, q[:, qt * 128 : (qt + 1) * 128], key)
16	            p = softmax.weigh_biased(k, raw, k["d_bias"][:, qt, h, :])
17	            softmax.turn_weights(k, tr, p, pT, qt, on_act=(3 * h + qt) % 2 == 1)
18	        ps = ps if h == 1 else mx.take([128, Q], F32)
19	        softmax.mix(k, ps[at : at + 64], lambda kt: k["d_va"][:, kt, h, :], pT, slice(0, Q))
20	        if h > 0:
21	            n = 128 if h == 1 else 64
22	            k.nc.vector.tensor_copy(out=out[:n, h // 2, ::-1], in_=ps[:n])
23	    k.window.post(0, out[:], rearrange="R p h (S t) -> S p h R t")
~~~

Longer lifetimes would take more bytes at d.attn, and Arena.lay_out at line 29 stops above 190 * 1024 bytes. The ring below the arena is SLOT_BYTES times SLOTS by src/common/stream.py line 4. What values do SLOT_BYTES and SLOTS have there, so that the room above the ring is known?

~~~text
$ grep -rnE 'SLOT_BYTES|SLOTS|^EPS|^Q\b|Q = |Q, |Arena\(' src
src/griffin/config.py:8:EPS = 1e-6
src/deberta/config.py:6:Q = 384
src/deberta/config.py:8:EPS = 1e-5
src/deberta/inputs.py:5:from src.deberta.config import D, HPC, KD, OWN, POS, Q, RUN, TOKENS
src/deberta/plan.py:5:from src.deberta.config import D, FF, HPC, KD, KF, Q, RUN, TOKENS, WID
src/deberta/attention.py:4:from src.deberta.config import HPC, Q, RUN
src/deberta/qkv.py:4:from src.deberta.config import HPC, KD, Q, TOKENS, WID
src/schedule.py:87:        k.arena = Arena(tc, stack, spans, STAGES, RING_BYTES)
src/common/stream.py:2:SLOT_BYTES = 12288
src/common/stream.py:3:SLOTS = 7
src/common/stream.py:4:RING_BYTES = SLOT_BYTES * SLOTS
src/common/stream.py:10:        assert n * 2 <= SLOT_BYTES, (name, shape)
src/common/stream.py:20:            off = self.base + SLOT_BYTES * (self.n % SLOTS)
src/common/consts.py:3:EPS = (1e-5, 1e-6)
src/fastc/config.py:5:EPS = 1e-5
src/zamba/config.py:9:EPS = 1e-5
~~~

The earlier grep shows f_cs, f_sign and the row spans of the f, g, z and d Columns ending at d.qkv; d_cols is not among the moved builds. The ring takes 12288 * 7 bytes, 86016 of the 194560 allowed, so 108544 bytes remain. Does extending the moved builds' inputs to d.attn let the changed kernel pass?

The message says sm_p_0, written at src/common/softmax.py:29, waits for bytes still held by f_cols_rows, g_cols_rows and z_cols_rows. The change in src/schedule.py moves f_inputs.build and both Columns builds behind d_attention.run, but src/fastc/plan.py:24, src/griffin/plan.py:21 and src/zamba/plan.py:21 end the row tiles at d.qkv, so Arena.lay_out gives their bytes to d.attn. The rows are released at the transposes in src/common/columns.py:26, into banks 1 and 6. Those banks wait for attention's own scores and mixes, which need sm_p. sm_s_3 meanwhile waits for sm_s_0, whose reader writes sm_p_0, so the waits close. f_cs and f_sign, read by the moved build, end at d.qkv as well, though the message does not name them.

~~~diff
--- a/src/fastc/plan.py
+++ b/src/fastc/plan.py
@@ -11,8 +11,8 @@
         s("f_hid1", KF * OWN * 2, "f.ffn1"), s("f_hid2", KF * OWN * 2, "f.ffn2"),
         s("f_xb1", D * 4, "d.end", "f.ffn1"), s("f_x1", D * 4, "f.ffn1", "f.out"), s("f_x1b", D * 4, "f.qkv", "f.out"),
         s("f_hall", KD * TOKENS * 2, "f.ffn1", "f.qkv"), s("f_edge", D * 4, "f.ffn1", "f.out"),
-        s("f_cs", 6 * 128 * 2, "d.in", "d.qkv", copies=2), s("f_C", TOKENS * 2, "d.qkv", "f.qkv"), s("f_S", TOKENS * 2, "d.qkv", "f.qkv"),
-        s("f_sign", 8, "d.in", "d.qkv"), s("f_mask", 40, "d.in", "f.conv"), s("f_side", 8, "d.in", "f.conv"),
+        s("f_cs", 6 * 128 * 2, "d.in", "d.attn", copies=2), s("f_C", TOKENS * 2, "d.qkv", "f.qkv"), s("f_S", TOKENS * 2, "d.qkv", "f.qkv"),
+        s("f_sign", 8, "d.in", "d.attn"), s("f_mask", 40, "d.in", "f.conv"), s("f_side", 8, "d.in", "f.conv"),
         s("f_perm", WIN * 2, "d.in", "f.conv"), s("f_diag", TAPS * KD * 256, "d.in", "f.conv"),
         s("f_rot", 384 * 4, "f.qkv", copies=4), s("f_qT", TOKENS * 2, "f.qkv", "f.attn"), s("f_kT", TOKENS * 2, "f.qkv", "f.attn"),
         s("f_va", 6 * HD * 2, "f.qkv", "f.attn"), s("f_mix", 8 * WIN * 2, "f.attn", "f.out"), s("f_mixr", 8 * WIN * 2, "f.attn", "f.out"),
@@ -21,7 +21,7 @@
         s("f_x4", D * 4, "f.end"), s("f_n5", D * 4, "f.end", copies=2), s("y1", D * 2, "f.end", "g.in"), s("f_bv", HD * 2, "d.in", "f.qkv"),
     ]
     out += vectors.spans("f", {n: D for n in ADDS}, "d.in", "f.end")
-    out += Columns.spans("f_cols", 118, "d.in", "d.qkv", "f.end")
+    out += Columns.spans("f_cols", 118, "d.in", "d.attn", "f.end")
     return out + softmax.spans("f.attn", "f.attn", 384) + norms.spans("f.ffn1", "f.end")
 def columns(ins):
     def v(name):
--- a/src/griffin/plan.py
+++ b/src/griffin/plan.py
@@ -18,7 +18,7 @@
         s("g_part", KD * ROW, "g.down"), s("y2T", ROW, "g.end", "z.in"), s("g_rows", ROW, "g.end"),
     ]
     out += [s("g_" + n, 2 * ROW, "g.gate", "g.scan", copies=2) for n in ("thr", "thi", "keep", "q", "iu", "trail")]
-    out += Columns.spans("g_cols", 25, "d.in", "d.qkv", "g.end")
+    out += Columns.spans("g_cols", 25, "d.in", "d.attn", "g.end")
     return out + rms.spans("g", TOKENS, "g.out", "g.mlp")
 def columns(ins):
     def v(name):
--- a/src/zamba/plan.py
+++ b/src/zamba/plan.py
@@ -18,7 +18,7 @@
         s("z_vd", 2 * HEADS * 256, "z.ssd"), s("z_mg", 2 * ROW, "z.ssd", copies=5), s("z_mo", HEADS * ROW, "z.ssd", "z.out"),
         s("z_part", FT * ROW, "z.out"), s("z_got", 16 * ROW, "z.ssd", "z.end"), s("zo_ss8", 2 * ROW, "z.ssd", "z.end"), s("z_yt", 4 * ROW, "z.end"), s("y3T", 2 * ROW, "z.end"), s("z_rows", 2 * ROW, "z.end"),
     ]
-    out += Columns.spans("z_cols", 16 + TAPS * TILES + HEADS + 2, "d.in", "d.qkv", "z.end")
+    out += Columns.spans("z_cols", 16 + TAPS * TILES + HEADS + 2, "d.in", "d.attn", "z.end")
     return out + rms.spans("z", TOKENS, "z.in", "z.conv") + rms.spans("zo", TOKENS, "z.ssd", "z.end")
 def columns(k):
     def v(name):
~~~

The build likely gets past attention, because no d.attn tile then lies on the row tiles, f_cs or f_sign, and the layout likely still fits in 190 * 1024 bytes. The kernel likely passes; the early windows and the later reuse of PSUM banks were not followed and remain a risk.

~~~text
tile_stack_deberta_fastc_griffin_zamba.py: 48 modules, 1487 lines
Relative error of output 0 in the simulator: 3.487e-03
Relative error of output 1 in the simulator: 4.725e-03
Relative error of output 2 in the simulator: 7.268e-03
Relative error of output 3 in the simulator: 8.355e-03
1 passed
~~~

The fix was run again with one part left out at a time (lines of the changed kernel):
- src/fastc/plan.py:14: not needed, the check passes without it.
- src/fastc/plan.py:24: needed; without it: E   concourse.bass_interp.DeadlockException: Deadlock detected!
- src/griffin/plan.py:21: needed; without it: E   concourse.bass_interp.DeadlockException: Deadlock detected!
- src/zamba/plan.py:21: needed; without it: E   concourse.bass_interp.DeadlockException: Deadlock detected!

What is left of the fix, which passes:

~~~diff
--- a/src/fastc/plan.py
+++ b/src/fastc/plan.py
@@ -21,7 +21,7 @@
         s("f_x4", D * 4, "f.end"), s("f_n5", D * 4, "f.end", copies=2), s("y1", D * 2, "f.end", "g.in"), s("f_bv", HD * 2, "d.in", "f.qkv"),
     ]
     out += vectors.spans("f", {n: D for n in ADDS}, "d.in", "f.end")
-    out += Columns.spans("f_cols", 118, "d.in", "d.qkv", "f.end")
+    out += Columns.spans("f_cols", 118, "d.in", "d.attn", "f.end")
     return out + softmax.spans("f.attn", "f.attn", 384) + norms.spans("f.ffn1", "f.end")
 def columns(ins):
     def v(name):
--- a/src/griffin/plan.py
+++ b/src/griffin/plan.py
@@ -18,7 +18,7 @@
         s("g_part", KD * ROW, "g.down"), s("y2T", ROW, "g.end", "z.in"), s("g_rows", ROW, "g.end"),
     ]
     out += [s("g_" + n, 2 * ROW, "g.gate", "g.scan", copies=2) for n in ("thr", "thi", "keep", "q", "iu", "trail")]
-    out += Columns.spans("g_cols", 25, "d.in", "d.qkv", "g.end")
+    out += Columns.spans("g_cols", 25, "d.in", "d.attn", "g.end")
     return out + rms.spans("g", TOKENS, "g.out", "g.mlp")
 def columns(ins):
     def v(name):
--- a/src/zamba/plan.py
+++ b/src/zamba/plan.py
@@ -18,7 +18,7 @@
         s("z_vd", 2 * HEADS * 256, "z.ssd"), s("z_mg", 2 * ROW, "z.ssd", copies=5), s("z_mo", HEADS * ROW, "z.ssd", "z.out"),
         s("z_part", FT * ROW, "z.out"), s("z_got", 16 * ROW, "z.ssd", "z.end"), s("zo_ss8", 2 * ROW, "z.ssd", "z.end"), s("z_yt", 4 * ROW, "z.end"), s("y3T", 2 * ROW, "z.end"), s("z_rows", 2 * ROW, "z.end"),
     ]
-    out += Columns.spans("z_cols", 16 + TAPS * TILES + HEADS + 2, "d.in", "d.qkv", "z.end")
+    out += Columns.spans("z_cols", 16 + TAPS * TILES + HEADS + 2, "d.in", "d.attn", "z.end")
     return out + rms.spans("z", TOKENS, "z.in", "z.conv") + rms.spans("zo", TOKENS, "z.ssd", "z.end")
 def columns(k):
     def v(name):
~~~

## Why

The change moved f_inputs.build and the g_cols_ and z_cols_ builds behind d_attention.run in src/schedule.py, while the spans of f_cols_rows, g_cols_rows and z_cols_rows still ended at d.qkv. The failed build names sm_p_0 waiting for bytes on which those three tiles were live. Their transposes, src/common/columns.py:26, write banks 1 and 6, which attention's scores and mixes also use; that this closes the cycle is inferred from source order, not isolated by a run. Leaving out any one of the three span extensions brought a deadlock back, while f_cs and f_sign stayed at d.qkv in the version that passed.

In these runs, row spans ending at d.qkv passed with the builds ahead of attention; with the builds behind it, all three ending at d.attn passed, and any one ending at d.qkv failed.

Read before the verdict: src/schedule.py:1-80, src/common/arena.py:1-80, src/fastc/plan.py:1-45, src/fastc/inputs.py:1-60, src/common/columns.py:1-50, src/deberta/plan.py:1-60, src/common/softmax.py:1-50, docs/trainium-docs/programming-models/02-tile.md:46-67, src/griffin/plan.py:1-40.
